# Will this change to a Trainium2 kernel pass its check?

The kernel runs 3 model parts in a row (internlm, longf, tinymoe) on the 8 cores of one Trainium2 chip. It is written with Tile and Bass and kept as a source tree under src/, which a build step joins into one file. The check builds it, runs it in the instruction-level simulator with the race detector on, and compares the outputs with a reference. The source before the change passes.

## The change

~~~diff
--- a/src/common/program.py
+++ b/src/common/program.py
@@ -13,7 +13,7 @@
         self.flips = Banks(self.arena, [0, 1])
         self.spread = Banks(self.arena, [2, 3, 4, 5])
         self.pairs = Banks(self.arena, [2, 3])
-        self.wide = Banks(self.arena, [2, 3, 4, 5], width=2)
+        self.wide = Banks(self.arena, [4, 5, 0, 1], width=2)
         self.turns = Banks(self.arena, [5, 4])
         self.mixes = Banks(self.arena, [5])
         self.heads = Banks(self.arena, [7, 6])
--- a/src/common/softmax.py
+++ b/src/common/softmax.py
@@ -3,7 +3,10 @@
     for n, score in enumerate(scores):
         low, bias, total = (small[:, m, n : n + 1] for m in range(3))
         nc.vector.reduce_max(low, score, axis=FREE, negate=True)
-        nc.vector.tensor_single_scalar(bias, low, scale, ALU.mult)
+        if scale == 1.0:
+            bias = low
+        else:
+            nc.vector.tensor_single_scalar(bias, low, scale, ALU.mult)
         nc.scalar.activation(weights[n], score, FN.Exp, bias=bias, scale=scale, accum_out=total)
 def normalize(nc, weights, small):
     for n, tile in enumerate(weights):
--- a/src/longf/attention.py
+++ b/src/longf/attention.py
@@ -3,7 +3,7 @@
 from src.common.pe import chain, flip
 from src.common.softmax import softmax
 from src.common.types import BF16, CORES, F32, P
-from src.longf.config import HEAD, HEADS, NEAR, NEAR_TILES, SCALE, TILES
+from src.longf.config import HEAD, HEADS, NEAR, NEAR_TILES, TILES
 @dataclass(frozen=True)
 class Group:
     queries: slice
@@ -23,18 +23,17 @@
     out = k.scores.take("score2", [group.count, width], F32)
     mine = slice(h * HEAD, (h + 1) * HEAD)
     keys = plan.qkT[mine, 1, group.keys[0] * P : (group.keys[-1] + 1) * P]
-    k.nc.tensor.matmul(out[:], lhsT=plan.qkT[mine, 0, group.queries], rhs=keys, start=True, stop=False)
-    adds = masks(k, plan, group)
-    for last, (at, mask) in enumerate(adds, 1):
-        pair = (k.consts.ident[: group.count, : group.count], mask[:])
-        chain(k.nc, out[:, at : at + mask.shape[-1]], [pair], start=False, stop=last == len(adds))
+    for n, (at, mask) in enumerate(masks(k, plan, group)):
+        lhsT = k.consts.ident[: group.count, : group.count]
+        k.nc.tensor.matmul(out[:, at : at + mask.shape[-1]], lhsT=lhsT, rhs=mask[:], start=n == 0, stop=False, skip_group_check=True)
+    k.nc.tensor.matmul(out[:], lhsT=plan.qkT[mine, 0, group.queries], rhs=keys, start=False, stop=True, skip_group_check=True)
     return out
 def score_heads(k, plan, group):
     plan.scored[group] = [score(k, plan, group, h)[:] for h in range(HEADS)]
 def soften(k, plan, group):
     tiles = plan.weighted[group] = [plan.weights.take() for _ in range(HEADS)]
     flat = [t[: group.count].rearrange("t j r -> t (j r)")[:, : len(group.keys) * P] for t in tiles]
-    softmax(k.nc, flat, plan.scored[group], SCALE, plan.small.take()[: group.count])
+    softmax(k.nc, flat, plan.scored[group], 1.0, plan.small.take()[: group.count])
 def weigh(k, plan, group):
     score_heads(k, plan, group)
     soften(k, plan, group)
@@ -50,9 +49,8 @@
 def mix_values(k, plan, group, out):
     sums = k.sums.take("mix2", [P, group.count], F32)
     for h in range(HEADS):
-        at = 2 * HEADS * HEAD + h * HEAD
         turned = plan.weighted[group][h]
-        pairs = [(plan.qkv[:, key, at : at + HEAD], turned[:, n, : group.count]) for n, key in enumerate(group.keys)]
+        pairs = [(plan.v[:, key, h * HEAD : (h + 1) * HEAD], turned[:, n, : group.count]) for n, key in enumerate(group.keys)]
         chain(k.nc, sums[h * HEAD : (h + 1) * HEAD, :], pairs)
     copy(k.nc, "act", out, sums[:] if group.count == NEAR else sums[:].rearrange("e (s t) -> e s t", s=CORES))
 def owned(plan, j):
--- a/src/longf/near.py
+++ b/src/longf/near.py
@@ -65,9 +65,10 @@
         wide_chain(k, plan.near_down, pairs, False, True, [h])
         copy(k.nc, engine, part[:, HALVES[h]], plan.near_down[h][:])
     rows.scatter(link, plan.near_parts[:], part[:])
-def sum_parts(k, link, plan):
-    out = half_tiles(k, "near_sum", NEAR_OWN)
-    wide_chain(k, out, [(plan.near_owners[:], plan.near_parts[:])], True, True)
-    norm_rows(k, plan, plan.near_rows[:], out)
+def sum_parts(k, plan):
+    plan.near_sums = half_tiles(k, "near_sum", NEAR_OWN)
+    wide_chain(k, plan.near_sums, [(plan.near_owners[:], plan.near_parts[:])], True, True)
+def norm_sums(k, link, plan):
+    norm_rows(k, plan, plan.near_rows[:], plan.near_sums)
     rows.gather(link, plan.near_out_rows[:], plan.near_rows[:])
 
--- a/src/longf/plan.py
+++ b/src/longf/plan.py
@@ -1,7 +1,7 @@
 from src.common.arena import D
 from src.common.memory import BIASES, EARLY, GATHERED, LATE, WEIGHTS2, WORK, WORK_END, X_OWN, Y_ALL
 from src.common.types import BF16, CORES, F32, P
-from src.longf.config import HALF, HEADS, HIDDEN_STEPS, NEAR, NEAR_OWN, NEAR_TILES, OWN, QKV, ROWS, STEPS, TILES, TOKENS, WIDTH
+from src.longf.config import HALF, HEAD, HEADS, HIDDEN_STEPS, NEAR, NEAR_OWN, NEAR_TILES, OWN, QKV, ROWS, STEPS, TILES, TOKENS, WIDTH
 class Plan:
     def __init__(self, k):
         a = k.arena
@@ -21,7 +21,7 @@
         self.weights = s.ring("weights2", [P, 3, P], BF16, 4, "attn2-crit2")
         self.weightsT = s.ring("weights2T", [P, 3, P], BF16, 4, "attn2-crit2")
         self.small = s.ring("small2", [P, 4, HEADS], F32, 4, "attn2-crit2")
-        self.qkv = s.take("qkv2", [P, TILES, QKV], BF16, "attn2-crit2")
+        self.v = s.take("v2", [P, TILES, HEADS * HEAD], BF16, "attn2-crit2")
         self.qkT = s.take("qk2T", [P, 2, TOKENS], BF16, "attn2-crit2")
         self.near_mask = s.take("near_mask", [NEAR, NEAR_TILES * P], BF16, "attn2-crit2")
         s = k.area(WORK, WORK_END - 1760)
@@ -48,7 +48,7 @@
         s = k.area(D + 1536, D + 3520)
         self.norms = s.take("norms", [P, 2, HALF], BF16, "attn2-ffn2")
         self.params = s.take("params", [P, 2 * STEPS + 1, 8], F32, "attn2-ffn2")
-        s = k.area(WORK_END - 1760, WORK_END - 128)
+        s = k.area(WORK_END - 1760, WORK_END - 160)
         self.scratch = s.ring("scratch2", [P, 24], F32, 2, "crit2-ffn2")
     def _own(self, k):
         s = k.area(X_OWN, Y_ALL)
--- a/src/longf/qkv.py
+++ b/src/longf/qkv.py
@@ -1,15 +1,23 @@
 from src.common.evac import copy
-from src.common.pe import chain, flip
-from src.common.types import BF16, F32, P
-from src.longf.config import HEAD, HEADS, QKV, ROW_QKV, ROWS, STEPS
+from src.common.pe import chain
+from src.common.types import F32, P
+from src.longf.config import HEAD, HEADS, ROW_QKV, ROWS, SCALE, STEPS
 WIDE = HEADS * HEAD
-def project(k, plan, j):
-    out = k.sums.take("qkv2", [P, QKV], F32)
-    bias = (k.consts.row(ROW_QKV, ROWS, P), plan.rows[:, 0:QKV])
-    chain(k.nc, out[:], [bias, *((plan.flipped[j][:, s, :], plan.w_qkv[:, s, :]) for s in range(STEPS))])
-    copy(k.nc, "act", plan.qkv[:, j, :], out[:])
-def flip_heads(k, plan, j):
-    bank = k.flips.take("flip", [P, 2, P], BF16)
-    flip(k.nc, bank, [plan.qkv[:, j, n * WIDE : (n + 1) * WIDE] for n in range(2)], k.consts.ident)
-    copy(k.nc, "dve", plan.qkT[:, :, j * P : (j + 1) * P], bank[:])
+QUERY, KEY, VALUE = range(3)
+def columns(which):
+    return slice(which * WIDE, (which + 1) * WIDE)
+def project(k, plan, j, *parts):
+    out, ones = k.sums.take("qkv2", [P, len(parts), P], F32), k.consts.row(ROW_QKV, ROWS, P)
+    for n, which in enumerate(parts):
+        bias, w = plan.rows[:, columns(which)], plan.w_qkv[:, :, columns(which)]
+        steps = [(plan.flipped[j][:, s, :], w[:, s, :]) for s in range(STEPS)]
+        pairs = [(ones, bias), *steps] if which == VALUE else [(bias, ones), *((w, xT) for xT, w in steps)]
+        chain(k.nc, out[:, n, :], pairs)
+    for n, which in enumerate(parts):
+        if which == VALUE:
+            copy(k.nc, "act", plan.v[:, j, :], out[:, n, :])
+        elif which == KEY:
+            copy(k.nc, "dve", plan.qkT[:, KEY, j * P : (j + 1) * P], out[:, n, :])
+        else:
+            k.nc.scalar.mul(plan.qkT[:, QUERY, j * P : (j + 1) * P], out[:, n, :], SCALE)
 
--- a/src/longf/tokens.py
+++ b/src/longf/tokens.py
@@ -6,7 +6,9 @@
     return before.y_near[FIRST_TILE + j][:]
 def flip_tokens(k, plan, before, j):
     plan.flipped[j] = plan.xT.take() if j < TILES - 1 else plan.last_xT
-    bank = k.flips.take("flip", [P, STEPS, P], BF16)
-    flip(k.nc, bank, cut(rows_of(before, j)), k.consts.ident)
-    copy(k.nc, "act" if j == TILES - 1 else "dve", plan.flipped[j][:], bank[:])
+    blocks, half = cut(rows_of(before, j)), STEPS // 2
+    for h, engine in enumerate(("dve", "act")):
+        bank, mine = k.flips.take("flip", [P, half, P], BF16), slice(h * half, (h + 1) * half)
+        flip(k.nc, bank, blocks[mine], k.consts.ident)
+        copy(k.nc, engine, plan.flipped[j][:, mine, :], bank[:])
 
--- a/src/schedule.py
+++ b/src/schedule.py
@@ -111,7 +111,8 @@
             lambda: near.lift(k, p),
             lambda: near.begin_lower(k, p),
             lambda: near.lower(k, self.link, p),
-            lambda: near.sum_parts(k, self.link, p),
+            lambda: near.sum_parts(k, p),
+            lambda: near.norm_sums(k, self.link, p),
         )
         near_attention = (
             lambda: attention2.score_heads(k, p, group),
@@ -140,8 +141,7 @@
             "flip_rows": lambda: params2.flip_rows(k, p),
             "spread_norm": lambda n: own.spread_norm(k, p, n),
             "flip2": lambda j: tokens2.flip_tokens(k, p, self.one, j),
-            "project2": lambda j: qkv2.project(k, p, j),
-            "flip_heads2": lambda j: qkv2.flip_heads(k, p, j),
+            "project2": lambda j, *parts: qkv2.project(k, p, j, *parts or (qkv2.KEY, qkv2.QUERY, qkv2.VALUE)),
             "links": lambda n: (own_links, last_links)[n](),
             "load_heads": lambda: self.load(loads2.head_loads(k, p, self.pool_core)),
             "load_biases": lambda: self.load(loads2.bias_loads(k, p, self.core)),
@@ -185,8 +185,9 @@
             "load_small": lambda: self.load(loads3.small_loads(k, p)),
             "load_lift": lambda x, *which: self.load(loads3.lift_loads(k, p, x, which or (0, 1))),
             "load_lower": lambda x: self.load(loads3.lower_loads(k, p, x)),
-            "widen_gain": lambda: k.nc.scalar.copy(p.gain[:], p.gain_raw[:]),
+            "merge_gains": lambda: tokens3.merge_gains(k, p, self.two),
             "flip3": lambda: tokens3.flip_tokens(k, p, self.two),
+            "keep3": lambda: tokens3.keep_tokens(k, p, self.two),
             "scales": lambda: tokens3.scales(k, p),
             "factors": lambda: tokens3.factors(k, p),
             "lift": lift,
--- a/src/score.py
+++ b/src/score.py
@@ -43,7 +43,6 @@
 near_consts = step("near_consts")
 flip2 = step("flip2")
 project2 = step("project2")
-flip_heads2 = step("flip_heads2")
 links = step("links")
 load_own = step("load_own")
 weigh2 = step("weigh2")
@@ -66,7 +65,8 @@
 load_small = step("load_small")
 flip_rows = step("flip_rows")
 scales = step("scales")
-widen_gain = step("widen_gain")
+merge_gains = step("merge_gains")
+keep3 = step("keep3")
 flip3 = step("flip3")
 factors = step("factors")
 lift = step("lift")
@@ -87,27 +87,26 @@
     square(4, 1), add_squares(4), mix(3), q(4, 0), near_part(3), q(4, 1), raise_heads(4), turn(4),
 )
 CROSSING = (
-    near_sum(1), q(0, 0), near_sum(2), q(0, 1), raise_query(), near_sum(3), wake(16), mark_sent(1), load_lift(1, 1, after=1),
-    load_lift(0, 1),
-    flip_heads(4), score(4), flip2(0), begin_weights(4), project2(0), flip2(1), flip_heads2(0), project2(1), wake(8), flip_heads2(1), flip2(2),
-    project2(2), mark(2), hold_sends(2), heads(1), flip_heads2(2), wake(6),
+    near_sum(1), wake(10), near_sum(2), wake(10), near_sum(3), wake(10), mark_sent(1), load_lift(1, 1, after=1), load_lift(0, 1),
+    flip2(0), project2(0), flip2(1), project2(1), wake(4), flip2(2), project2(2, 1, 2), mark(2), hold_sends(2), heads(1),
 )
 LONGF = (
     near_attend(0), near_attend(1), near(0), wake(16), near_attend(2), near_attend(3), heads(2), mark_sent(3),
     load_lift(0, 0, after=3), load_lower(0), load_small(),
-    end_weights(4), flip_weights(4), flip_rows(), mix(4), wake(16),
-    near(1), near_part(4, "act", "act"), far_out(1), near(2), near(3), near(4), far_copy(1), wake(8), near(5), near(6), heads(3),
-    near_sum(4), far_out(2), wake(8),
-    near(7), heads(4), mark_sent(4), load_lift(2, 1, after=4), load_lift(2, 0), far_copy(2), turn_query(), far_out(3), far_copy(3), flip2(3),
-    project2(3), flip_query(), weigh2(0), flip_heads2(3), score(0), widen_gain(),
+    flip_heads(4), score(4), project2(2, 0), q(0, 0), begin_weights(4), q(0, 1), raise_query(), flip_rows(),
+    near(1), far_out(1), near(2), near(3), far_copy(1), near(4), wake(8), near(5), near(6), heads(3),
+    end_weights(4), far_out(2), far_copy(2), flip_weights(4), wake(8), mix(4),
+    near(7), near_part(4, "act", "act"), near(8), heads(4), mark_sent(4), load_lift(2, 1, after=4), load_lift(2, 0),
+    merge_gains(), turn_query(), far_out(3), far_copy(3), weigh2(0), flip_query(), wake(8),
 )
 TINYMOE = (
-    flip3(), begin_weights(0), weigh2(1), flip_weights2(0), lift(0, 0), mix2(0), end_weights(0), lift(0, 1), flip_weights2(1), weigh2(2),
-    flip_weights(0), lift(0, 2), mix2(1), mix(0), heads(0), weigh2(3), lift(0, 3), flip_weights2(2), far_out(4), far_copy(4), mix2(2),
-    flip_weights2(3), mix2(3), load_own(), links(0), own(0), near_part(0), load_lower(1), load_lift(3),
-    load_lower(2), lift(1, 0), scales(), lift(1, 1), far_out(0), lift(1, 2), far_copy(0), factors(), gate(0), lift(1, 3), gate(1),
-    spread_norm(0), spread_norm(1), first_sum(), lower(0), lift(2, 0), lift(2, 1), own(1), lift(2, 2), lift(2, 3), own(2), mark_sent(6),
-    load_lift(4, after=6), load_lower(3), load_lower(4), gate(2), lower(1), expert(3), own_lift(0), own_lift(1), own_lift(2),
+    flip3(), flip_weights2(0), mix2(0), lift(0, 0), keep3(), weigh2(1), lift(0, 1), near_sum(4), score(0), lift(0, 2), begin_weights(0),
+    flip_weights2(1), mix2(1), lift(0, 3), end_weights(0), scales(), lift(1, 0), flip_weights(0), factors(), lift(1, 1), mix(0), heads(0),
+    gate(0), flip2(3), far_out(4), far_copy(4), project2(3), lift(1, 2), weigh2(2), lift(1, 3), weigh2(3), gate(1), flip_weights2(2),
+    flip_weights2(3), mix2(2), mix2(3), load_own(), links(0), own(0), near_part(0), load_lower(1), load_lift(3),
+    load_lower(2), far_out(0), far_copy(0), lift(2, 0), lift(2, 1),
+    spread_norm(0), spread_norm(1), first_sum(), lower(0), lift(2, 2), lift(2, 3), own(1), gate(2), lower(1), own(2), mark_sent(6),
+    load_lift(4, after=6), load_lower(3), load_lower(4), expert(3), own_lift(0), own_lift(1), own_lift(2),
     own_lower(0), own_lower(1), own_lower(2), own(3), own_lower(3), own_lower(4), own_lower(5), own(4), links(1), send_far(),
     store_near(1, 2, 3, 4), store_far(), expert(4), own(5), lower(4), finish(0), own(6), own(7), finish(1), finish(2),
 )
--- a/src/tinymoe/experts.py
+++ b/src/tinymoe/experts.py
@@ -1,11 +1,12 @@
 from src.common.pe import chain
 from src.common.types import ALU, F32, FN, P
 from src.tinymoe.config import BANK_COLUMNS, EXPERTS, HIDDEN_STEPS, SOURCE_WIDTH, STEPS, TOKENS, WIDTH
+from src.tinymoe.tokens import ORDER
 def lift_banks(k, count=2):
     return [k.lifts.take("lift", [P, HIDDEN_STEPS, TOKENS], F32) for _ in range(count)]
 def lift_matrix(k, plan, w, bank, steps):
     for f in steps:
-        last = chain(k.nc, bank[:, f, :], [(w[:, s, f * P : (f + 1) * P], plan.hT[:, s, :]) for s in range(STEPS)])
+        last = chain(k.nc, bank[:, f, :], [(w[:, s, f * P : (f + 1) * P], plan.hT[:, s, :]) for s in ORDER])
     return last
 def lift(k, plan, x, quarter, sums):
     which, half = divmod(quarter, 2)
--- a/src/tinymoe/plan.py
+++ b/src/tinymoe/plan.py
@@ -33,9 +33,9 @@
         self.yT = d.take("yT", [P, source, TOKENS], BF16, "moe-moe2")
         self.squares = d.take("squares", [P, source, TOKENS], BF16, "moe")
         self.hidden = k.area(D, D + 1536).ring("hidden3", [P, HIDDEN_STEPS, TOKENS], BF16, 2, "moe-moe2")
-        s = k.area(WORK_END - 128, WORK_END)
+        s = k.area(WORK_END - 160, WORK_END)
         self.gain_raw = s.take("gain3", [P, STEPS // 2, 2], BF16, "attn2-moe2")
-        self.gain = s.take("gain3_wide", [P, STEPS // 2, 2], F32, "attn2-moe2")
+        self.merged = s.take("merged", [P, 2, STEPS], F32, "attn2-moe2")
         self.gates = s.take("gates", [TOKENS, EXPERTS], BF16, "attn2-moe2")
         s = k.area(D + 28_672, D + 36_864)
         self.parts = s.take("parts3", [TOKENS, CORES, COLUMNS], BF16, "ffn2-out")
--- a/src/tinymoe/tokens.py
+++ b/src/tinymoe/tokens.py
@@ -1,20 +1,31 @@
-from src.common.evac import scaled
 from src.common.norms import scale_and_shift
 from src.common.pe import chain, flip
 from src.common.types import ALU, BF16, F32, FN, P
+from src.longf.config import NORMS, ROW_NORMS
 from src.longf.params import norm_of, pair_columns
 from src.tinymoe.config import EPS, EXPERTS, SOURCE_WIDTH, STEPS, TOKENS
 SOURCE_STEPS = SOURCE_WIDTH // P
+ORDER = [n + at for n in range(SOURCE_STEPS) for at in range(0, STEPS, SOURCE_STEPS)]
+def merge_gains(k, plan, before):
+    for which in range(2):
+        row = ROW_NORMS + NORMS.index(("g_m", "b_m")[which])
+        source = before.params[:, SOURCE_STEPS : 2 * SOURCE_STEPS, row]
+        for at in range(0, STEPS, SOURCE_STEPS):
+            gain = plan.gain_raw[:].rearrange("p s b -> p (s b)")[:, at : at + SOURCE_STEPS]
+            k.nc.vector.tensor_tensor(plan.merged[:, which, at : at + SOURCE_STEPS], source, gain, ALU.mult)
 def flip_tokens(k, plan, before):
-    for b, engine in enumerate(("act", "dve")):
-        bank, mine = k.flips.take("flip", [P, SOURCE_STEPS // 2, TOKENS], BF16), range(b, SOURCE_STEPS, 2)
-        flip(k.nc, bank, [before.near_out_rows[:, pair_columns(n)] for n in mine], k.consts.ident)
-        for n in mine:
-            gain, bias = norm_of(before, "m", n, pairs=True)
-            scale_and_shift(k.nc, engine, plan.yT[:, n, :], bank[:, n // 2, :], gain, bias)
-    for n in range(STEPS):
-        engine = "act" if n % 4 == 3 else "dve"
-        scaled(k.nc, engine, plan.hT[:, n, :], plan.yT[:, n % SOURCE_STEPS, :], plan.gain[:, n // 2, n % 2 : n % 2 + 1])
+    plan.banks = []
+    for b in range(2):
+        bank = k.flips.take("flip", [P, SOURCE_STEPS // 2, TOKENS], BF16)
+        flip(k.nc, bank, [before.near_out_rows[:, pair_columns(n)] for n in range(b, SOURCE_STEPS, 2)], k.consts.ident)
+        plan.banks.append(bank)
+    for n in ORDER:
+        gain, bias = (plan.merged[:, which, n : n + 1] for which in range(2))
+        scale_and_shift(k.nc, ("dve", "act")[n % 2], plan.hT[:, n, :], plan.banks[n % 2][:, n % SOURCE_STEPS // 2, :], gain, bias)
+def keep_tokens(k, plan, before):
+    for n in range(SOURCE_STEPS):
+        gain, bias = norm_of(before, "m", n, pairs=True)
+        scale_and_shift(k.nc, ("dve", "act")[n % 2], plan.yT[:, n, :], plan.banks[n % 2][:, n // 2, :], gain, bias)
 def scales(k, plan):
     nc = k.nc
     nc.scalar.activation(plan.squares[:], plan.yT[:], FN.Square)
~~~

## Review

No result has been printed yet; the diff moves PSUM banks and reorders the score, and src/common/program.py holds the bank lists that the diff edits. Which pools take which banks, and under which names does the rest of the kernel reach them?

~~~text
$ cat -n src/common/program.py | sed -n '1,29p'
1	from src.common.arena import END, SMALL, Area, Arena, Banks
2	from src.common.consts import Consts
3	from src.common.order import Marks
4	from src.common.stream import Stream
5	CONSTANTS_END = SMALL + 1376
6	class Program:
7	    def __init__(self, tc, ins, outs, stack):
8	        self.tc, self.nc, self.ins, self.outs = tc, tc.nc, ins, outs
9	        self.arena = Arena(tc, stack)
10	        self.consts = Consts(self.nc, Area(self.arena, SMALL, CONSTANTS_END))
11	        self.marks = Marks(tc)
12	        self.stream = Stream(tc, self.marks)
13	        self.flips = Banks(self.arena, [0, 1])
14	        self.spread = Banks(self.arena, [2, 3, 4, 5])
15	        self.pairs = Banks(self.arena, [2, 3])
16	        self.wide = Banks(self.arena, [2, 3, 4, 5], width=2)
17	        self.turns = Banks(self.arena, [5, 4])
18	        self.mixes = Banks(self.arena, [5])
19	        self.heads = Banks(self.arena, [7, 6])
20	        self.parts = Banks(self.arena, [4, 5])
21	        self.far = Banks(self.arena, [6, 7])
22	        self.near = Banks(self.arena, [2, 3])
23	        self.scores = Banks(self.arena, [4, 5, 0, 1, 0, 1, 0, 1, 0, 1])
24	        self.sums = Banks(self.arena, [6, 7])
25	        self.lifts = Banks(self.arena, [2, 3, 4, 5])
26	        self.lone = Banks(self.arena, [0])
27	        self.own = Banks(self.arena, [0, 4, 5])
28	    def area(self, start=CONSTANTS_END, end=END):
29	        return Area(self.arena, start, end)
~~~

The bank lists of program.py put scores on 4, 5, 0, 1 and later 0 and 1 in turn, and flips on 0 and 1 as well. The change rewrites the score so that the masks start the accumulation and the query-key product stops it. What do masks, score, flip_weights and mix_values of src/longf/attention.py do before the change, and over which columns do the masks run?

~~~text
$ cat -n src/longf/attention.py | sed -n '1,63p'
1	from dataclasses import dataclass
2	from src.common.evac import copy
3	from src.common.pe import chain, flip
4	from src.common.softmax import softmax
5	from src.common.types import BF16, CORES, F32, P
6	from src.longf.config import HEAD, HEADS, NEAR, NEAR_TILES, SCALE, TILES
7	@dataclass(frozen=True)
8	class Group:
9	    queries: slice
10	    count: int
11	    keys: range
12	def near_group():
13	    return Group(slice(1, 2 * NEAR, 2), NEAR, range(NEAR_TILES))
14	def tile_group(j):
15	    return Group(slice(j * P, (j + 1) * P), P, range(max(0, j - 1), min(TILES, j + 2)))
16	def masks(k, plan, group):
17	    if group.count == NEAR:
18	        return [(0, plan.near_mask)]
19	    own = group.queries.start // P
20	    return [(n * P, k.consts.since if key < own else k.consts.upto) for n, key in enumerate(group.keys) if key != own]
21	def score(k, plan, group, h):
22	    width = len(group.keys) * P
23	    out = k.scores.take("score2", [group.count, width], F32)
24	    mine = slice(h * HEAD, (h + 1) * HEAD)
25	    keys = plan.qkT[mine, 1, group.keys[0] * P : (group.keys[-1] + 1) * P]
26	    k.nc.tensor.matmul(out[:], lhsT=plan.qkT[mine, 0, group.queries], rhs=keys, start=True, stop=False)
27	    adds = masks(k, plan, group)
28	    for last, (at, mask) in enumerate(adds, 1):
29	        pair = (k.consts.ident[: group.count, : group.count], mask[:])
30	        chain(k.nc, out[:, at : at + mask.shape[-1]], [pair], start=False, stop=last == len(adds))
31	    return out
32	def score_heads(k, plan, group):
33	    plan.scored[group] = [score(k, plan, group, h)[:] for h in range(HEADS)]
34	def soften(k, plan, group):
35	    tiles = plan.weighted[group] = [plan.weights.take() for _ in range(HEADS)]
36	    flat = [t[: group.count].rearrange("t j r -> t (j r)")[:, : len(group.keys) * P] for t in tiles]
37	    softmax(k.nc, flat, plan.scored[group], SCALE, plan.small.take()[: group.count])
38	def weigh(k, plan, group):
39	    score_heads(k, plan, group)
40	    soften(k, plan, group)
41	def flip_weights(k, plan, group):
42	    turned = []
43	    for h, engine in enumerate(("dve", "act")):
44	        bank = k.flips.take("flip", [P, len(group.keys), group.count], BF16)
45	        weights = plan.weighted[group][h]
46	        flip(k.nc, bank, [weights[: group.count, n, :] for n in range(len(group.keys))], k.consts.ident)
47	        turned.append(plan.weightsT.take())
48	        copy(k.nc, engine, turned[h][:, : len(group.keys), : group.count], bank[:])
49	    plan.weighted[group] = turned
50	def mix_values(k, plan, group, out):
51	    sums = k.sums.take("mix2", [P, group.count], F32)
52	    for h in range(HEADS):
53	        at = 2 * HEADS * HEAD + h * HEAD
54	        turned = plan.weighted[group][h]
55	        pairs = [(plan.qkv[:, key, at : at + HEAD], turned[:, n, : group.count]) for n, key in enumerate(group.keys)]
56	        chain(k.nc, sums[h * HEAD : (h + 1) * HEAD, :], pairs)
57	    copy(k.nc, "act", out, sums[:] if group.count == NEAR else sums[:].rearrange("e (s t) -> e s t", s=CORES))
58	def owned(plan, j):
59	    return plan.mix[:].rearrange("e (s j t) -> e s j t", s=CORES, j=TILES)[:, :, j, :]
60	def gather_near(link, plan):
61	    link.gather(plan.near_mix_all[:], plan.near_mix[:], "R e t -> S e R t")
62	def scatter_own(link, plan):
63	    link.scatter(plan.mix_all[:], plan.mix[:], "R e (S t) -> S e R t")
~~~

The diff places flip_weights2(0) and its two k.flips tiles between flip3 and keep3, while attention.py lines 43 to 48 show that it takes k.flips for both heads: plan.banks is read by keep3 after banks 0 and 1 were taken anew. Other hazards are the unmasked columns of the score and xT held longer. Which files say how Tile treats a tile put over another?

~~~text
$ grep -rnE 'overlap|released|release\b|deadlock|cycle' docs
(library or docs, not printed)
~~~

The attention.py lines answered that in a tile group the masks leave the own key's columns out: with the change the query-key product runs there with start=False. Where do the docs describe the start flag and the extent it clears?

~~~text
$ grep -rnE 'skip_group_check|pending.?zero|zero region|accumulat.*start|start=True|start flag|2KB|has_written' docs
(library or docs, not printed)
~~~

docs/trainium-docs/memories/02-psum.md lines 14 and 105 to 173 closed the start hazard: one start clears the bits of the whole bank over the quadrants written, so the unmasked columns are overwritten. docs/SKILL.md line 167 named offset tiles of a pool, but was cut short: to which page does it send the question of tiles put at an offset?

~~~text
$ cat -n docs/SKILL.md | sed -n '167,167p'
(library or docs, not printed)
~~~

docs/SKILL.md line 167 named programming-models/02-tile.md and its section on tile offsets. On which lines of that page do the offset section and the rules on waits and order stand?

~~~text
$ grep -rnE 'Tile offsets|offset=|reads? of|another tile|program order|deadlock' docs/trainium-docs/programming-models/02-tile.md
(library or docs, not printed)
~~~

The page docs/trainium-docs/programming-models/02-tile.md showed at line 48 that the first write to a tile placed by offset waits until earlier tiles on the same bytes have been used for the last time. What does line 57 to 63 say of an access that comes after the new tile's write, and are instructions reordered?

~~~text
$ cat -n docs/trainium-docs/programming-models/02-tile.md | sed -n '44,112p'
(library or docs, not printed)
~~~

02-tile.md line 48 answered that the first write to a tile placed by offset waits for the last use of the earlier tiles on its bytes, and line 110 that the default scheduler may reorder. Whether keep3 may be moved ahead of the copies of flip_weights2(0) depends on the scheduler mode. Which mode does run in src/schedule.py set, and over which steps?

~~~text
$ cat -n src/schedule.py | sed -n '159,204p'
159	    def tinymoe(self):
160	        k, p = self.k, self.three
161	        sums, hidden = {}, {}
162	        def lift(x, *quarters):
163	            for quarter in quarters or range(4):
164	                experts3.lift(k, p, x, quarter, sums.setdefault(x, []))
165	        def gate(x):
166	            hidden[x] = experts3.gate(k, p, x, sums[x])
167	        pipeline = Pipeline(k.tc)
168	        def step(x):
169	            hidden[x] = pipeline.step(k, p, x, hidden[x - 1], self.sums)
170	        def lower(x):
171	            if x == 0:
172	                self.sums = experts3.output_banks(k)
173	            experts3.lower(k, p, x, hidden[x], self.sums)
174	        last_steps = (
175	            lambda: (output3.partial(k, p, self.sums), output3.scatter(self.link, p)),
176	            lambda: output3.finish(k, self.link, p),
177	            lambda: self.link.collect(
178	                [self.two.landed, p.landed],
179	                lambda: (own.store_output(k, self.two), output3.store(k, p)),
180	                ENGINE.SP,
181	                ENGINE.Activation,
182	            ),
183	        )
184	        return {
185	            "load_small": lambda: self.load(loads3.small_loads(k, p)),
186	            "load_lift": lambda x, *which: self.load(loads3.lift_loads(k, p, x, which or (0, 1))),
187	            "load_lower": lambda x: self.load(loads3.lower_loads(k, p, x)),
188	            "widen_gain": lambda: k.nc.scalar.copy(p.gain[:], p.gain_raw[:]),
189	            "flip3": lambda: tokens3.flip_tokens(k, p, self.two),
190	            "scales": lambda: tokens3.scales(k, p),
191	            "factors": lambda: tokens3.factors(k, p),
192	            "lift": lift,
193	            "gate": gate,
194	            "lower": lower,
195	            "expert": step,
196	            "finish": lambda n: last_steps[n](),
197	        }
198	def run(tc, ins, outs, stack):
199	    with tc.manual_schedule():
200	        s = Schedule(Program(tc, ins, outs, stack))
201	        s.begin()
202	        for steps in (score.INTERNLM, score.CROSSING, score.LONGF, score.TINYMOE):
203	            s.play(steps)
204	        s.links.close()
~~~

02-tile.md line 110 pointed to its section on the manual schedule for orders that are not those of the default scheduler, and schedule.py lines 199 to 203 put all four scores in tc.manual_schedule. What does manual_schedule fix on each engine, and what happens where a wait runs against that order?

~~~text
$ grep -rnE 'manual_schedule|Manual schedule|manual order' docs/trainium-docs/programming-models/02-tile.md
(library or docs, not printed)
~~~

Line 184 of 02-tile.md answered that inside the region, where engines= is not given, each engine issues in the written order, and that Tile still adds the waits for the data. The engines behind the words act and dve have not been shown. Which engine instructions does scale_and_shift of norms.py issue for keep3, with the PSUM bank as an input?

~~~text
$ cat -n src/common/norms.py | sed -n '1,41p'
1	from src.common.types import ALU, FN
2	def mean_square(nc, out, row, width, junk):
3	    nc.scalar.activation(junk, row, FN.Square, scale=width**-0.5, accum_out=out)
4	def inverse_root(nc, out, value, eps, half):
5	    nc.gpsimd.tensor_scalar_add(out, value, eps)
6	    nc.gpsimd.tensor_tensor(out, out, half, ALU.pow)
7	def row_stats(nc, out, pieces, scratch):
8	    for n, piece in enumerate(pieces):
9	        nc.vector.bn_stats(scratch[:, 6 * n : 6 * n + 6], piece)
10	    nc.vector.bn_aggr(out, scratch[:, : 6 * len(pieces)])
11	def standardize(nc, outs, halves, mine, eps, scratch, half):
12	    safe, root, shift = (scratch[:, n : n + 1] for n in range(3))
13	    nc.vector.tensor_scalar_add(safe, mine[:, 1:2], eps)
14	    nc.gpsimd.tensor_tensor(root, safe, half, ALU.pow)
15	    nc.vector.scalar_tensor_tensor(shift, mine[:, 0:1], -1.0, root, ALU.mult, ALU.mult)
16	    nc.scalar.activation(outs[0], halves[0], FN.Identity, bias=shift, scale=root)
17	    nc.vector.tensor_scalar(outs[1], halves[1], scalar1=root, scalar2=shift, op0=ALU.mult, op1=ALU.add)
18	def scale_and_shift(nc, engine, out, src, gain, bias):
19	    if engine == "act":
20	        nc.scalar.activation(out, src, FN.Identity, bias=bias, scale=gain)
21	    else:
22	        nc.vector.tensor_scalar(out, src, scalar1=gain, scalar2=bias, op0=ALU.mult, op1=ALU.add)
23	def standardize_pairs(nc, out, z, eps, scratch, half):
24	    stats, mine, other, total = scratch[:, 0:6], scratch[:, 6:8], scratch[:, 8:10], scratch[:, 10:12]
25	    gap, square, var, root, mean, shift = (scratch[:, n : n + 1] for n in range(12, 18))
26	    row_stats(nc, mine, [z], stats)
27	    nc.vector.tensor_copy(other[0:64, :], mine[64:128, :])
28	    nc.vector.tensor_copy(other[64:128, :], mine[0:64, :])
29	    nc.vector.tensor_tensor(total, mine, other, ALU.add)
30	    nc.vector.tensor_tensor(gap, mine[:, 0:1], other[:, 0:1], ALU.subtract)
31	    nc.vector.scalar_tensor_tensor(square, gap, 0.25, gap, ALU.mult, ALU.mult)
32	    nc.vector.scalar_tensor_tensor(var, total[:, 1:2], 0.5, square, ALU.mult, ALU.add)
33	    nc.vector.tensor_scalar_add(var, var, eps)
34	    nc.gpsimd.tensor_tensor(root, var, half, ALU.pow)
35	    nc.vector.tensor_single_scalar(mean, total[:, 0:1], 0.5, ALU.mult)
36	    nc.vector.scalar_tensor_tensor(shift, mean, -1.0, root, ALU.mult, ALU.mult)
37	    nc.scalar.activation(out, z, FN.Identity, bias=shift, scale=root)
38	def add_parts(nc, out, parts):
39	    nc.vector.tensor_tensor(parts[:, 0:4, :], parts[:, 0:4, :], parts[:, 4:8, :], ALU.add)
40	    nc.vector.tensor_tensor(parts[:, 0:2, :], parts[:, 0:2, :], parts[:, 2:4, :], ALU.add)
41	    nc.vector.tensor_tensor(out, parts[:, 0, :], parts[:, 1, :], ALU.add)
~~~

norms.py lines 18 to 22 put keep3 on the scalar and vector engines. What do lines 182 to 215 of 02-tile.md say of a wait against the written order?

~~~text
$ cat -n docs/trainium-docs/programming-models/02-tile.md | sed -n '182,215p'
(library or docs, not printed)
~~~

Besides the cycle, the change keeps xT in use until later steps. Where does src/longf/plan.py place xT and last_xT, and until which phase?

~~~text
$ cat -n src/longf/plan.py | sed -n '1,68p'
1	from src.common.arena import D
2	from src.common.memory import BIASES, EARLY, GATHERED, LATE, WEIGHTS2, WORK, WORK_END, X_OWN, Y_ALL
3	from src.common.types import BF16, CORES, F32, P
4	from src.longf.config import HALF, HEADS, HIDDEN_STEPS, NEAR, NEAR_OWN, NEAR_TILES, OWN, QKV, ROWS, STEPS, TILES, TOKENS, WIDTH
5	class Plan:
6	    def __init__(self, k):
7	        a = k.arena
8	        s = k.area(WEIGHTS2, X_OWN)
9	        self.w_qkv = s.take("w2_qkv", [P, STEPS, QKV], BF16, "load-attn2")
10	        self.w_o = s.take("w2_o", [P, STEPS, WIDTH], BF16, "load-ffn2")
11	        self.w_up = s.take("w2_up", [P, STEPS, HIDDEN_STEPS * P], BF16, "load-ffn2")
12	        self.w_down = s.take("w2_down", [P, HIDDEN_STEPS, WIDTH], BF16, "load-ffn2")
13	        s = k.area(BIASES, WORK)
14	        self.rows = s.take("rows", [ROWS, WIDTH], BF16, "load-ffn2")
15	        self.b_up = s.take("b_up", [HIDDEN_STEPS, P], BF16, "load-ffn2")
16	        self._attention(k)
17	        self._near(k)
18	        self._own(k)
19	    def _attention(self, k):
20	        s = k.area(EARLY, LATE)
21	        self.weights = s.ring("weights2", [P, 3, P], BF16, 4, "attn2-crit2")
22	        self.weightsT = s.ring("weights2T", [P, 3, P], BF16, 4, "attn2-crit2")
23	        self.small = s.ring("small2", [P, 4, HEADS], F32, 4, "attn2-crit2")
24	        self.qkv = s.take("qkv2", [P, TILES, QKV], BF16, "attn2-crit2")
25	        self.qkT = s.take("qk2T", [P, 2, TOKENS], BF16, "attn2-crit2")
26	        self.near_mask = s.take("near_mask", [NEAR, NEAR_TILES * P], BF16, "attn2-crit2")
27	        s = k.area(WORK, WORK_END - 1760)
28	        self.mix = s.take("mix2", [P, TOKENS], BF16, "attn2-ffn2")
29	        self.mix_all = s.take("mix2_all", [P, CORES, OWN], BF16, "attn2-ffn2")
30	        self.scored, self.weighted, self.flipped = {}, {}, {}
31	    def _near(self, k):
32	        a = k.arena
33	        s = k.area(LATE, LATE + 4096)
34	        self.xT = s.ring("x2T", [P, STEPS, P], BF16, 2, "attn2-crit2")
35	        self.last_xT = a.sbuf("last_x2T", [P, STEPS, P], BF16, WORK_END - 3296, "crit2")
36	        self.near_mix = s.take("near_mix", [P, NEAR], BF16, "attn2-crit2")
37	        self.near_owners = s.take("near_owners", [NEAR, NEAR_OWN], BF16, "attn2-crit2")
38	        self.picks = [s.take("pick", [P, NEAR], BF16, "attn2-crit2") for _ in range(2)]
39	        s = k.area(LATE + 4096, LATE + 8192)
40	        self.near_hidden = s.take("near_hidden", [P, HIDDEN_STEPS, NEAR], BF16, "crit2")
41	        self.near_midT = s.take("near_midT", [P, STEPS, NEAR], BF16, "crit2")
42	        self.near_wide = s.ring("near_wide", [NEAR, WIDTH], BF16, 1, "crit2")
43	        s = k.area(D + 3520, D + 8192)
44	        self.near_mix_all = s.take("near_mix_all", [P, CORES, NEAR], BF16, "load-crit2")
45	        self.near_parts = s.take("near_parts", [NEAR, WIDTH], BF16, "load-crit2")
46	        self.near_rows = s.take("near_rows", [NEAR_OWN, WIDTH], BF16, "crit2")
47	        self.near_out_rows = a.sbuf("near_out_rows", [NEAR, WIDTH], BF16, D, "load-crit2")
48	        s = k.area(D + 1536, D + 3520)
49	        self.norms = s.take("norms", [P, 2, HALF], BF16, "attn2-ffn2")
50	        self.params = s.take("params", [P, 2 * STEPS + 1, 8], F32, "attn2-ffn2")
51	        s = k.area(WORK_END - 1760, WORK_END - 128)
52	        self.scratch = s.ring("scratch2", [P, 24], F32, 2, "crit2-ffn2")
53	    def _own(self, k):
54	        s = k.area(X_OWN, Y_ALL)
55	        self.total = s.take("total2", [P, STEPS, OWN], BF16, "ffn2")
56	        self.midT = s.take("mid2T", [P, STEPS, OWN], BF16, "ffn2")
57	        s = k.area(WEIGHTS2, WEIGHTS2 + 4608)
58	        self.hidden = s.take("hidden2", [P, HIDDEN_STEPS, TOKENS], BF16, "ffn2-out")
59	        self.wide = s.take("wide2", [P, HALF], BF16, "ffn2-out")
60	        self.y = s.take("y2", [P, HALF], BF16, "ffn2-out")
61	        s = k.area(WEIGHTS2 + 4608, WEIGHTS2 + 13_824)
62	        self.part = [s.take("part2", [P, CORES, STEPS // 2, OWN], BF16, "moe") for _ in range(2)]
63	        s = k.area(GATHERED + 4096, GATHERED + 16_384)
64	        self.midT_all = s.take("mid2T_all", [P, CORES, STEPS, OWN], BF16, "ffn2")
65	        self.parts = [s.take("parts2", [P, CORES, STEPS // 2 * OWN], BF16, "ffn2") for _ in range(2)]
66	        s = k.area(GATHERED + 19_456, GATHERED + 20_480)
67	        self.x_own = s.take("x2_own", [P, HALF], BF16, "ffn2")
68	        self.eighth = s.take("b_down_eighth", [P, STEPS], F32, "ffn2")
~~~

src/longf/plan.py line 34 showed xT as a ring of two. The bank cycle of flip3, flip_weights2(0) and keep3 weighs most. Does the check stop at a deadlock?

## Verdict

1. The change splits flip3: plan.banks holds two k.flips tiles, on banks 0 and 1 (program.py line 13), which keep3 reads again. Before, tinymoe/tokens.py's flip_tokens finished with them itself, making yT.
2. The new TINYMOE runs flip3, flip_weights2(0), mix2(0), lift(0, 0), keep3. attention.py lines 43 to 48 take two k.flips tiles in flip_weights2(0), again banks 0 and 1, transpose into them and copy out on vector and scalar.
3. 02-tile.md line 48: the first write to a tile placed by offset waits for the last use of earlier tiles on its bytes. That last use is keep3, on vector and scalar (norms.py lines 18 to 22).
4. schedule.py lines 199 to 203 hold the written order on each engine. keep3 stands behind the copies of flip_weights2(0), which need the transposes, which need keep3: a cycle. 02-tile.md line 206 asks for a written order that can be carried out; the deadlock it names, for a slot that only a later instruction of the same engine frees, is narrower than this cycle over several engines.
5. Closed: start clears a whole bank over its quadrants (02-psum.md line 14), so unmasked columns are overwritten; the xT ring of two is taken by flip2(0), flip2(1), flip2(2), so tile 2 survives until project2(2, 0).
6. Open: link order of near_sum(4). It weighs less than the cycle.

Forecast: deadlock.

## The check

~~~text
tile_stack_internlm_longf_tinymoe.py: 40 modules, 1604 lines
E   concourse.bass_interp.DeadlockException: Deadlock detected!
E   Tile x2_own_85_195 (needed by I-2098, InstDMACopy from src/longf/loads.py:32) is waiting for a slot of tag 'x2_own_85' (without tag= or offset=, a tile's tag is its name) of pool 'arena' (bufs=1); live tiles on the bytes of that tag's free slots: mix_all_23_133.
E   Tile flip_291_1629 (needed by I-1630, InstMatmult from src/common/pe.py:10) is waiting for a slot of tag 'flip_291' (without tag= or offset=, a tile's tag is its name) of pool 'banks' (bufs=1); live tiles on the bytes of that tag's free slots: flip_289_1609.
E   If tiles on the same bytes must be live at the same time, give one of them other bytes, for example with offset= or a larger ring window.
Core 0 deadlocked waiting for tile slot x2_own_85_195 (space=SB, bytes=98304, tag=Some("x2_own_85_arena_97")) in I-2098
Core 0 deadlocked waiting for tile slot flip_291_1629 (space=PSUM, bytes=262144, tag=Some("flip_291_banks_100")) in I-1630
(cores stuck: [0]; every core's waits and its program are in check.log)
1 failed
~~~

## Finding the cause

The check answered with a deadlock: flip_291 waits at pe.py line 10 for flip_289, which is live on its bytes. A cure may place flip3 behind mix2(0), with lift(0, 0) between it and keep3. Which banks does lift(0, 0) take in src/tinymoe/experts.py, and does lift(0, 2) meet score(0) there?

~~~text
$ cat -n src/tinymoe/experts.py | sed -n '1,42p'
1	from src.common.pe import chain
2	from src.common.types import ALU, F32, FN, P
3	from src.tinymoe.config import BANK_COLUMNS, EXPERTS, HIDDEN_STEPS, SOURCE_WIDTH, STEPS, TOKENS, WIDTH
4	from src.tinymoe.tokens import ORDER
5	def lift_banks(k, count=2):
6	    return [k.lifts.take("lift", [P, HIDDEN_STEPS, TOKENS], F32) for _ in range(count)]
7	def lift_matrix(k, plan, w, bank, steps):
8	    for f in steps:
9	        last = chain(k.nc, bank[:, f, :], [(w[:, s, f * P : (f + 1) * P], plan.hT[:, s, :]) for s in ORDER])
10	    return last
11	def lift(k, plan, x, quarter, sums):
12	    which, half = divmod(quarter, 2)
13	    if half == 0:
14	        sums += lift_banks(k, 1)
15	    lift_matrix(k, plan, (plan.gate, plan.up)[which][x], sums[which], (2 * half, 2 * half + 1))
16	def gate(k, plan, x, sums):
17	    nc = k.nc
18	    gated, lifted, hidden = plan.gated.take(), plan.lifted.take(), plan.hidden.take()
19	    wide = [P, HIDDEN_STEPS, TOKENS]
20	    nc.vector.tensor_tensor(gated[:], sums[0][:], plan.root[:].unsqueeze(1).to_broadcast(wide), ALU.mult)
21	    nc.scalar.activation(gated[:], gated[:], FN.Silu)
22	    nc.vector.tensor_tensor(lifted[:], sums[1][:], plan.factor[:, x, :].unsqueeze(1).to_broadcast(wide), ALU.mult)
23	    nc.vector.tensor_tensor(hidden[:], gated[:], lifted[:], ALU.mult)
24	    return hidden
25	def lower(k, plan, x, hidden, sums):
26	    if x == EXPERTS - 1:
27	        for c, bank in enumerate(sums):
28	            residual(k, plan, c, bank)
29	    for c, bank in enumerate(sums):
30	        for f in range(HIDDEN_STEPS):
31	            columns = plan.down[x][:, f, c * BANK_COLUMNS : (c + 1) * BANK_COLUMNS]
32	            first, last = (x, f) == (0, 0), (x, f) == (EXPERTS - 1, HIDDEN_STEPS - 1)
33	            end = k.nc.tensor.matmul(bank[:], lhsT=hidden[:, f, :], rhs=columns, start=first, stop=last, skip_group_check=True)
34	    return end
35	def residual(k, plan, c, bank):
36	    for at in range(0, BANK_COLUMNS, 2 * P):
37	        s = (c * BANK_COLUMNS + at) // (2 * P) % (SOURCE_WIDTH // (2 * P))
38	        for b in range(2):
39	            out = bank[:, at + b : at + 2 * P : 2]
40	            k.nc.tensor.matmul(out, lhsT=plan.yT[:, 2 * s + b, :], rhs=k.consts.eighth[:], start=False, stop=False, skip_group_check=True)
41	def output_banks(k):
42	    return [k.arena.psum("down3", [TOKENS, BANK_COLUMNS], F32, bank) for bank in (1, 6, 7)][: WIDTH // BANK_COLUMNS]
~~~

The message also names x2_own_85, which waits for mix_all_23, in a DMA from src/longf/loads.py line 32. It matters whether this is a second cycle or follows from the first. Where does check.log name x2_own, mix_all_23, flip_289 and flip_291, and what is stuck behind them?

~~~text
$ grep -rnE 'x2_own_85|mix_all_23|flip_289|flip_291|flip_290|last reader|next on' check.log
8065:Core 0 deadlocked waiting for tile slot x2_own_85_195 (space=SB, bytes=98304, tag=Some("x2_own_85_arena_97")) in instruction I-2098
8066:Core 0 deadlocked waiting for tile slot flip_291_1629 (space=PSUM, bytes=262144, tag=Some("flip_291_banks_100")) in instruction I-1630
11306:E   Tile x2_own_85_195 (needed by I-2098, InstDMACopy from src/longf/loads.py:32) is waiting for a slot of tag 'x2_own_85' (without tag= or offset=, a tile's tag is its name) of pool 'arena' (bufs=1); live tiles on the bytes of that tag's free slots: mix_all_23_133.
11307:E   Tile flip_291_1629 (needed by I-1630, InstMatmult from src/common/pe.py:10) is waiting for a slot of tag 'flip_291' (without tag= or offset=, a tile's tag is its name) of pool 'banks' (bufs=1); live tiles on the bytes of that tag's free slots: flip_289_1609.
~~~

The message puts mix_all_23 on the bytes of x2_own_85, and output.py line 33 reads plan.mix_all[i] in project_far. Which tile of src/internlm/plan.py lies there, and on which engine does src/longf/loads.py line 32 load x2_own?

~~~text
$ grep -rnE 'mix_all|x_own|load_own_rows' src
src/schedule.py:49:        arrivals = (*near, *one.mix_all, two.near_mix_all, two.near_parts, two.near_out_rows)
src/schedule.py:100:            self.connect([t[:] for t in (p.mix_all, p.midT_all, *p.parts, self.one.near_parts[0])], 5, "own")
src/schedule.py:149:            "load_own": lambda: loads2.load_own_rows(k, p, self.one),
src/internlm/output.py:28:    link.gather(plan.mix_all[i][:], plan.mixed[i][:], "R e g t -> S e R g t")
src/internlm/output.py:33:    heads = [(plan.mix_all[i][:, r, g, :], plan.w_far[:, r, g, :]) for r in range(CORES) for g in range(QUERIES)]
src/internlm/plan.py:30:        self.mix_all = [a.sbuf("mix_all", [P, CORES, QUERIES, P], BF16, GATHERED + 4096 * i, "load-crit2") for i in tiles]
src/longf/near.py:30:    wide_chain(k, plan.near_out, [(plan.near_mix_all[:, r, :], plan.w_o[:, r, :]) for r in range(WORKERS)], False, True)
src/longf/plan.py:29:        self.mix_all = s.take("mix2_all", [P, CORES, OWN], BF16, "attn2-ffn2")
src/longf/plan.py:44:        self.near_mix_all = s.take("near_mix_all", [P, CORES, NEAR], BF16, "load-crit2")
src/longf/plan.py:67:        self.x_own = s.take("x2_own", [P, HALF], BF16, "ffn2")
src/longf/own.py:11:    k.nc.tensor.matmul(out[:], lhsT=k.consts.ident[:], rhs=plan.x_own[:], start=True, stop=False, skip_group_check=True)
src/longf/own.py:12:    pairs = [(k.consts.row(ROW_O, ROWS, OWN), plan.rows[:]), *((plan.mix_all[:, r, :], plan.w_o[:, r, :]) for r in range(WORKERS))]
src/longf/attention.py:59:    link.gather(plan.near_mix_all[:], plan.near_mix[:], "R e t -> S e R t")
src/longf/attention.py:61:    link.scatter(plan.mix_all[:], plan.mix[:], "R e (S t) -> S e R t")
src/longf/loads.py:27:def load_own_rows(k, plan, before):
src/longf/loads.py:32:            k.nc.sync.dma_start(out=plan.x_own[at : at + ROWS_A_TILE, :], in_=rows)
~~~

loads.py line 32 runs on nc.sync; internlm/plan.py line 30 puts mix_all[4] under x2_own, read by far_out(4), behind the stuck transpose; lift(0, 0) and lift(0, 2) take lifts, banks 2 and 3. lift(1, 0) takes bank 4 and flip_weights(0) runs after it: what are TILES and QUERIES, and which of them chooses flips or turns?

~~~text
$ grep -rnE '= ' src/internlm/config.py
2:TOKENS = 640
3:WIDTH = 2048
4:TILES = TOKENS // 128
5:EPS = 1e-6
6:SCALE = 0.088388348
7:HEAD = 128
8:QUERIES = 2
9:STEPS = WIDTH // 128
10:TURNED = QUERIES + 1
11:QKV = (QUERIES + 2) * HEAD
12:WEIGHTS = (("w_q", QUERIES * HEAD), ("w_k", HEAD), ("w_v", HEAD))
13:CHUNKS = 2
14:ANGLE_PARTS = (range(1), range(1, TILES))
15:READ = 768
16:FAR_COLUMNS = (WIDTH - READ) // 8
17:OWN = (TILES - 1) * ROWS
18:SPOT = 32
~~~

check.log lines 8065 and 8066 name I-2098 and I-1630 as stuck on tile slots. What do the lines around them tell of the tile slots still held and of further instructions that would be next on each engine?

~~~text
$ cat -n check.log | sed -n '8055,8080p'
8055	Core 0, ins I-4455, BassTileRelease from test_sim_stack_internlm_longf_tinymoe.py::865 deadlocked waiting for instruction I-3209, InstTensorScalarPtr from src/common/norms.py:32 to complete in instruction I-4455
8056	Core 0, ins I-4455, BassTileRelease from test_sim_stack_internlm_longf_tinymoe.py::865 deadlocked waiting for instruction I-3213, InstTensorScalarPtr from src/common/norms.py:36 to complete in instruction I-4455
8057	Core 0, ins I-4455, BassTileRelease from test_sim_stack_internlm_longf_tinymoe.py::865 deadlocked waiting for instruction I-3202, InstBNStats from src/common/norms.py:9 to complete in instruction I-4455
8058	Core 0, ins I-4455, BassTileRelease from test_sim_stack_internlm_longf_tinymoe.py::865 deadlocked waiting for instruction I-3206, InstTensorTensor from src/common/norms.py:29 to complete in instruction I-4455
8059	Core 0, ins I-4455, BassTileRelease from test_sim_stack_internlm_longf_tinymoe.py::865 deadlocked waiting for instruction I-3210, InstTensorScalarPtr from src/common/norms.py:33 to complete in instruction I-4455
8060	Core 0, ins I-4455, BassTileRelease from test_sim_stack_internlm_longf_tinymoe.py::865 deadlocked waiting for instruction I-3203, InstBNStatsAggregate from src/common/norms.py:10 to complete in instruction I-4455
8061	Core 0, ins I-4455, BassTileRelease from test_sim_stack_internlm_longf_tinymoe.py::865 deadlocked waiting for instruction I-3207, InstTensorTensor from src/common/norms.py:30 to complete in instruction I-4455
8062	Core 0, ins I-4455, BassTileRelease from test_sim_stack_internlm_longf_tinymoe.py::865 deadlocked waiting for instruction I-3214, InstActivation from src/common/norms.py:37 to complete in instruction I-4455
8063	Core 0, ins I-4455, BassTileRelease from test_sim_stack_internlm_longf_tinymoe.py::865 deadlocked waiting for instruction I-3211, InstTensorTensor from src/common/norms.py:34 to complete in instruction I-4455
8064	Core 0, ins I-4455, BassTileRelease from test_sim_stack_internlm_longf_tinymoe.py::865 deadlocked waiting for instruction I-3204, InstTensorCopy from src/common/norms.py:27 to complete in instruction I-4455
8065	Core 0 deadlocked waiting for tile slot x2_own_85_195 (space=SB, bytes=98304, tag=Some("x2_own_85_arena_97")) in instruction I-2098
8066	Core 0 deadlocked waiting for tile slot flip_291_1629 (space=PSUM, bytes=262144, tag=Some("flip_291_banks_100")) in instruction I-1630
~~~

TILES is 640 // 128 = 5, so flip_weights(0) with count 1 takes k.turns, banks 5 and 4, both, while lift(1, 0), before it, holds bank 4 until gate(1): a second cycle. Where do near_parts[4], x_rows and y_rows lie, which near_sum(4) now uses after hT is written?

~~~text
$ cat -n src/internlm/plan.py | sed -n '8,70p'
8	    HEAD,
9	    OWN,
10	    QUERIES,
11	    READ,
12	    ROWS,
13	    STEPS,
14	    TILES,
15	    TURNED,
16	    WEIGHTS,
17	    WIDTH,
18	)
19	class Plan:
20	    def __init__(self, k):
21	        a = k.arena
22	        tiles = range(TILES)
23	        self.x = [a.sbuf("x", [P, WIDTH], BF16, C + 4096 * i, "load-attn2" if i == TILES - 1 else "load-attn1") for i in tiles]
24	        s, self.w = k.area(C + 20_480, C + 36_864), [[None] * len(WEIGHTS) for _ in range(CHUNKS)]
25	        for w in (1, 2, 0):
26	            for c in range(CHUNKS):
27	                name, width = WEIGHTS[w]
28	                self.w[c][w] = s.take(name, [P, STEPS // CHUNKS, width], BF16, "load-attn2")
29	        self.xT = Ring(a, "xT", [P, STEPS, P], BF16, A, 2, "attn1")
30	        self.mix_all = [a.sbuf("mix_all", [P, CORES, QUERIES, P], BF16, GATHERED + 4096 * i, "load-crit2") for i in tiles]
31	        s = k.area(D + 28_672, D + 36_864)
32	        self.w_far = s.take("w_far", [P, CORES, QUERIES, FAR_COLUMNS], BF16, "load-crit2")
33	        self.w_near = s.take("w_near", [P, QUERIES, READ], BF16, "load-crit2")
34	        s = k.area(Y_ALL, Y_ALL + 20_480)
35	        self.y_near = {i: s.take("y_near", [P, READ], BF16, "load-attn2") for i in tiles if i}
36	        self.near_parts = {i: s.take("near_parts", [P, READ], BF16, "load-attn2") for i in tiles if i}
37	        self.near_part = s.ring("near_part", [P, READ], BF16, 2, "attn1-attn2")
38	        self.x_rows = s.take("x_rows", [OWN + ROWS, READ], BF16, "load-moe")
39	        self.y_rows = s.take("y_rows", [P, READ], BF16, "attn1-ffn2")
40	        self.y_far = s.take("y_far", [P, TILES * FAR_COLUMNS], BF16, "load-moe")
41	        self.far = k.nc.dram_tensor("far", [CORES, P, TILES * FAR_COLUMNS], BF16)
42	        self.first = k.nc.dram_tensor("first", [CORES, ROWS, READ], BF16)
43	        self.near_parts[0] = a.sbuf("first_parts", [P, READ], BF16, GATHERED + 16_384, "moe")
44	        self.y_first = a.sbuf("y_first", [ROWS, READ], BF16, GATHERED + 17_920, "moe")
45	        self.first_xT = a.sbuf("first_xT", [P, STEPS, P], BF16, A + 8192, "attn1-attn2")
46	        self.junk = Ring(a, "junk", [P, WIDTH], BF16, A + 24_576, 1, "load-attn1")
47	        self.xg = Ring(a, "xg", [P, WIDTH], BF16, A + 28_672, 2, "load-attn1")
48	        self.gain = a.sbuf("gain", [P, WIDTH], BF16, B + 25_600, "load-attn1")
49	        self.gain_row = a.sbuf("gain_row", [1, WIDTH], BF16, B + 29_696, "load")
50	        s = k.area(WORK, WORK_END)
51	        self.angles = [
52	            [s.take(name, [P, len(part), HEAD // 2], BF16, "load-attn1") for name in ("cos", "sin")] for part in ANGLE_PARTS
53	        ]
54	        self.root = s.take("root", [P, TILES], F32, "load-attn1")
55	        self.mean_square = s.take("mean_square", [P, TILES], F32, "load-attn1")
56	        self.squares = s.take("squares", [P, 2], F32, "load-attn1")
57	        self.raw = s.ring("raw", [P, TURNED, HEAD], BF16, 1, "attn1")
58	        self.qk = s.ring("qk", [P, TURNED, HEAD], BF16, 1, "attn1")
59	        self.part = s.ring("part", [P, 2, TURNED, HEAD], BF16, 1, "attn1")
60	        self.qkT = s.take("qkT", [P, TILES, TURNED, P], BF16, "attn1")
61	        self.v = s.take("v", [P, TILES, HEAD], BF16, "attn1")
62	        self.weights = s.ring("weights", [P, TILES, P], BF16, 2, "attn1")
63	        self.weightsT = s.ring("weightsT", [P, TILES, QUERIES, P], BF16, 1, "attn1")
64	        self.small = s.ring("small", [P, 4, QUERIES], F32, 4, "attn1")
65	        self.mix = k.area(X_OWN, Y_ALL).ring("mix", [P, QUERIES, P], BF16, TILES, "attn1-attn2")
66	        self.scaled, self.flipped, self.projected, self.raws, self.heads = {}, {}, {}, {}, {}
67	        self.scores, self.scored, self.weighted, self.mixed, self.far_sums = {}, {}, {}, {}, {}
68	    def angles_of(self, i):
69	        part = next(n for n, tiles in enumerate(ANGLE_PARTS) if i in tiles)
70	        return [t[:, i - ANGLE_PARTS[part][0], :] for t in self.angles[part]]
~~~

The internlm plan is opened beside this for the places of near_sum(4)'s tiles. In the new TINYMOE scales() stands between keep3() and flip_weights(0), and factors() after flip_weights(0); both are in src/tinymoe/tokens.py: which tiles and banks do they read and take there, and do they free the bank of k.sums before project2(3)?

~~~text
$ cat -n src/tinymoe/tokens.py | sed -n '1,50p'
1	from src.common.norms import scale_and_shift
2	from src.common.pe import chain, flip
3	from src.common.types import ALU, BF16, F32, FN, P
4	from src.longf.config import NORMS, ROW_NORMS
5	from src.longf.params import norm_of, pair_columns
6	from src.tinymoe.config import EPS, EXPERTS, SOURCE_WIDTH, STEPS, TOKENS
7	SOURCE_STEPS = SOURCE_WIDTH // P
8	ORDER = [n + at for n in range(SOURCE_STEPS) for at in range(0, STEPS, SOURCE_STEPS)]
9	def merge_gains(k, plan, before):
10	    for which in range(2):
11	        row = ROW_NORMS + NORMS.index(("g_m", "b_m")[which])
12	        source = before.params[:, SOURCE_STEPS : 2 * SOURCE_STEPS, row]
13	        for at in range(0, STEPS, SOURCE_STEPS):
14	            gain = plan.gain_raw[:].rearrange("p s b -> p (s b)")[:, at : at + SOURCE_STEPS]
15	            k.nc.vector.tensor_tensor(plan.merged[:, which, at : at + SOURCE_STEPS], source, gain, ALU.mult)
16	def flip_tokens(k, plan, before):
17	    plan.banks = []
18	    for b in range(2):
19	        bank = k.flips.take("flip", [P, SOURCE_STEPS // 2, TOKENS], BF16)
20	        flip(k.nc, bank, [before.near_out_rows[:, pair_columns(n)] for n in range(b, SOURCE_STEPS, 2)], k.consts.ident)
21	        plan.banks.append(bank)
22	    for n in ORDER:
23	        gain, bias = (plan.merged[:, which, n : n + 1] for which in range(2))
24	        scale_and_shift(k.nc, ("dve", "act")[n % 2], plan.hT[:, n, :], plan.banks[n % 2][:, n % SOURCE_STEPS // 2, :], gain, bias)
25	def keep_tokens(k, plan, before):
26	    for n in range(SOURCE_STEPS):
27	        gain, bias = norm_of(before, "m", n, pairs=True)
28	        scale_and_shift(k.nc, ("dve", "act")[n % 2], plan.yT[:, n, :], plan.banks[n % 2][:, n // 2, :], gain, bias)
29	def scales(k, plan):
30	    nc = k.nc
31	    nc.scalar.activation(plan.squares[:], plan.yT[:], FN.Square)
32	    total = k.sums.take("squares", [TOKENS, 1], F32)
33	    chain(nc, total[:], [(plan.squares[:, n, :], k.consts.one[:]) for n in range(SOURCE_STEPS)])
34	    nc.vector.tensor_scalar(plan.scale[:], total[:], scalar1=1.0 / SOURCE_WIDTH, scalar2=EPS, op0=ALU.mult, op1=ALU.add)
35	    nc.gpsimd.tensor_tensor(plan.scale[:], plan.scale[:], k.consts.half[:TOKENS, :], ALU.pow)
36	    nc.vector.tensor_copy(plan.high[:], plan.scale[:])
37	    nc.vector.tensor_tensor(plan.low[:], plan.scale[:], plan.high[:], ALU.subtract)
38	    for n, part in enumerate((plan.high, plan.low)):
39	        nc.vector.tensor_scalar_mul(plan.scales[:, n, :], k.consts.ident[:TOKENS, :TOKENS], part[:])
40	def factors(k, plan):
41	    nc = k.nc
42	    both = [plan.scales[:, n, :] for n in range(2)]
43	    root = k.sums.take("root", [P, TOKENS], F32)
44	    chain(nc, root[:], [(k.consts.one[:TOKENS, :].to_broadcast([TOKENS, P]), scale) for scale in both])
45	    nc.vector.tensor_copy(plan.root[:], root[:])
46	    factor = k.sums.take("factor", [P, EXPERTS, TOKENS], F32)
47	    for x in range(EXPERTS):
48	        chain(nc, factor[:, x, :], [(plan.gates[:, x : x + 1].to_broadcast([TOKENS, P]), scale) for scale in both])
49	    nc.vector.tensor_copy(plan.factor[:], factor[:])
~~~

The tokens lines are opened beside this. The patch has to copy whole lines that occur once in src/score.py: what are the exact lines of TINYMOE that hold flip3, flip_weights2(0), lift(1, 0), flip_weights(0) and gate(1)?

~~~text
$ grep -rnE 'flip3\(\)|lift\(1, |flip_weights\(0\)|gate\(|keep3\(\)' src/score.py
80:    spread_gain(), wake(20), scale(0), flip(0), stats(0), load_w_o(), load_biases(), load_rows(), load_lift(1, 0),
90:    near_sum(1), wake(10), near_sum(2), wake(10), near_sum(3), wake(10), mark_sent(1), load_lift(1, 1, after=1), load_lift(0, 1),
103:    flip3(), flip_weights2(0), mix2(0), lift(0, 0), keep3(), weigh2(1), lift(0, 1), near_sum(4), score(0), lift(0, 2), begin_weights(0),
104:    flip_weights2(1), mix2(1), lift(0, 3), end_weights(0), scales(), lift(1, 0), flip_weights(0), factors(), lift(1, 1), mix(0), heads(0),
105:    gate(0), flip2(3), far_out(4), far_copy(4), project2(3), lift(1, 2), weigh2(2), lift(1, 3), weigh2(3), gate(1), flip_weights2(2),
108:    spread_norm(0), spread_norm(1), first_sum(), lower(0), lift(2, 2), lift(2, 3), own(1), gate(2), lower(1), own(2), mark_sent(6),
~~~

tokens.py lines 16 to 28 show banks 0 and 1 read again by keep3; internlm/plan.py line 63 keeps weightsT for mix(0), and score.py lines 103 and 104 hold both orders. Does the kernel pass with flip3 behind mix2(0) and flip_weights(0) ahead of lift(1, 0)?

The message names flip_291, wanted by the transpose at pe.py line 10, and flip_289, still live on its bytes. In score.py line 103 flip3 fills two k.flips tiles, flip_weights2(0) takes both banks again, and keep3 reads the first two afterwards (tokens.py line 28). The transposes wait for keep3, which stands on vector and scalar behind the copies of those transposes. x2_own follows from it: mix_all_23 waits for far_out(4), behind the stuck transpose. A second cycle of the same kind stands in line 104: lift(1, 0) takes bank 4 of k.lifts and holds it until gate(1), while flip_weights(0), after it, takes k.turns, banks 5 and 4. Both orders came with the change.

~~~diff
--- a/src/score.py
+++ b/src/score.py
@@ -100,8 +100,8 @@
     merge_gains(), turn_query(), far_out(3), far_copy(3), weigh2(0), flip_query(), wake(8),
 )
 TINYMOE = (
-    flip3(), flip_weights2(0), mix2(0), lift(0, 0), keep3(), weigh2(1), lift(0, 1), near_sum(4), score(0), lift(0, 2), begin_weights(0),
-    flip_weights2(1), mix2(1), lift(0, 3), end_weights(0), scales(), lift(1, 0), flip_weights(0), factors(), lift(1, 1), mix(0), heads(0),
+    flip_weights2(0), mix2(0), flip3(), lift(0, 0), keep3(), weigh2(1), lift(0, 1), near_sum(4), score(0), lift(0, 2), begin_weights(0),
+    flip_weights2(1), mix2(1), lift(0, 3), end_weights(0), scales(), flip_weights(0), lift(1, 0), factors(), lift(1, 1), mix(0), heads(0),
     gate(0), flip2(3), far_out(4), far_copy(4), project2(3), lift(1, 2), weigh2(2), lift(1, 3), weigh2(3), gate(1), flip_weights2(2),
     flip_weights2(3), mix2(2), mix2(3), load_own(), links(0), own(0), near_part(0), load_lower(1), load_lift(3),
     load_lower(2), far_out(0), far_copy(0), lift(2, 0), lift(2, 1),
~~~

The build likely finds an order: between flip3 and keep3 stands lift(0, 0) alone, on bank 2, and bank 4 is free of turns before lift(1, 0). The simulated run likely passes; its link order for near_sum(4) is the part that was read least.

~~~text
tile_stack_internlm_longf_tinymoe.py: 40 modules, 1604 lines
Relative error of output 0 in the simulator: 3.739e-03
Relative error of output 1 in the simulator: 7.063e-03
Relative error of output 2 in the simulator: 8.013e-03
1 passed
~~~

## Why

In src/score.py the change put flip_weights2(0) between flip3 and keep3. flip3 fills two k.flips tiles on banks 0 and 1, flip_weights2(0) takes both banks again, and keep3 still reads the first two. The transposes of flip_weights2(0) wait for keep3, which stands on the vector and scalar engines behind the copies of those same transposes. Tile's scheduler stopped the build with flip_291 waiting while flip_289 was live. The kernel passed once flip3 followed mix2(0) and flip_weights(0) preceded lift(1, 0). Both moves went into one patch, so the runs isolate neither; the second was meant for a cycle on bank 4 that the message did not name.

Taking the flip banks anew before keep3's reads failed; before the change and in the passing version, the flip3 tiles had their last read before their banks were taken again.

Read before the verdict: src/common/program.py:1-29, src/longf/attention.py:1-63, docs/SKILL.md:167-167, docs/trainium-docs/programming-models/02-tile.md:44-112, src/schedule.py:159-204, src/common/norms.py:1-41, docs/trainium-docs/programming-models/02-tile.md:182-215, src/longf/plan.py:1-68.
